# Will this change to a Trainium2 kernel pass its check?

The kernel runs 3 model parts in a row (swinl, vae, smol135) on the 8 cores of one Trainium2 chip. It is written with Tile and Bass and kept as a source tree under src/, which a build step joins into one file. The check builds it, runs it in the instruction-level simulator with the race detector on, and compares the outputs with a reference. The source before the change passes.

## The change

~~~diff
--- a/src/schedule.py
+++ b/src/schedule.py
@@ -112,22 +112,23 @@
     cache.rotations(k)
     cache.blanks(k)
     keys.drain()
-    busy(4)
+    for o in range(v_config.KT):
+        v_qkv.own_queries(k, o)
+    busy(2)
     tail.combine(k, busy)
     k.step("m_pre")
     s_store.store(k, rows)
     fetch()
 GAPS = dict(
-    projected=(1, 2),
+    projected=(0, 3),
     selected=(0, 1),
-    turned=(1, 1),
-    scored=(2, 2),
-    weighted=(0, 2),
-    valued=(2, 4),
+    turned=(0, 2),
+    scored=(2, 3),
+    weighted=(0, 0),
     sent=(5, 2),
-    summed=(3, 0),
-    hidden=(2, 0),
-    parted=(3, 0),
+    summed=(1, 1),
+    hidden=(0, 2),
+    parted=(7, 0),
 )
 def smol(k):
     work = Filler({name: pieces for name, (pieces, _) in GAPS.items()})
@@ -140,9 +141,11 @@
     k.step("m_attn")
     cache.pad_scores(k)
     m_attend.scores(k, gap)
-    m_attend.values(k, gap)
-    gap("valued")
+    m_attend.turn(k)
     m_attend.shares(k)
+    gap("weighted")
+    m_attend.values(k)
+    m_attend.spread_shares(k)
     m_attend.mix(k)
     k.nc.scalar.preload_act_table_set("silu_and_others")
     gap("sent")
--- a/src/smol/attend.py
+++ b/src/smol/attend.py
@@ -17,12 +17,13 @@
     nc.vector.tensor_reduce(out=m[:, 0:1], in_=flat[:, 0:COLS], axis=AX.X, op=ALU.max, negate=True)
     gap("scored")
     nc.scalar.activation(out=p[:], in_=flat[:, 0:COLS], func=FN.Exp, bias=m[:, 0:1], accum_out=m[:, 1:2])
-def values(k, gap):
-    nc, p, pT, turn, acc, v = k.nc, k.sb("m_p"), k.sb("m_pT"), k.ps("m_pTp"), k.ps("m_s")[:, 0, : SEQ * KV * DH], k.sb("m_v")
+def turn(k):
+    nc, acc = k.nc, k.ps("m_pTp")
     for j in range(6):
-        nc.tensor.transpose(turn[:, j, :], p[:, j * 128 : (j + 1) * 128], k.sb("eye")[:])
-    nc.vector.tensor_copy(out=pT[:], in_=turn[:])
-    gap("weighted")
+        nc.tensor.transpose(acc[:, j, :], k.sb("m_p")[:, j * 128 : (j + 1) * 128], k.sb("eye")[:])
+    nc.vector.tensor_copy(out=k.sb("m_pT")[:], in_=acc[:])
+def values(k):
+    nc, pT, acc, v = k.nc, k.sb("m_pT"), k.ps("m_s")[:, 0, : SEQ * KV * DH], k.sb("m_v")
     out = acc.rearrange("p (i e) -> p i e", e=DH)
     for c in range(4):
         parts, tiles = slice(32 * c, 32 * c + 32), class_tiles(c)
@@ -45,8 +46,9 @@
     nc.vector.tensor_reduce(out=small[:, 32:64], in_=across(wl), axis=AX.X, op=ALU.add)
     nc.vector.reciprocal(out=small[:, 64:96], in_=small[:, 32:64])
     nc.vector.tensor_tensor(out=d, in0=w, in1=small[:, 64:96].unsqueeze(1).to_broadcast([1, 4, 32]), op=ALU.mult)
-    back = k.ps("m_few")[:, 256:257]
-    nc.tensor.matmul(back, lhsT=side[:, 2, :], rhs=one[0:1, 0:1], start=True, stop=True)
+def spread_shares(k):
+    nc, back = k.nc, k.ps("m_few")[:, 256:257]
+    nc.tensor.matmul(back, lhsT=k.sb("m_side")[:, 2, :], rhs=k.sb("eye32")[0:1, 0:1], start=True, stop=True)
     nc.vector.tensor_scalar(out=k.sb("m_weight")[:], in0=k.sb("m_stack")[:], scalar1=back, scalar2=None, op0=ALU.mult)
 def mix(k):
     nc, acc, pv, w, out = k.nc, k.ps("m_few")[:, 288 : 288 + 2 * SEQ * G].rearrange("p (b s g) -> p b s g", b=SEQ, s=2), k.sb("m_pv"), k.sb("m_weight"), k.sb("m_mix")
--- a/src/vae/own.py
+++ b/src/vae/own.py
@@ -17,7 +17,7 @@
         copies_at(k, range(IN), [ks, *vs])
     return fetch
 def pieces(k):
-    out = [lambda o=o: qkv.own_queries(k, o) for o in range(KT)]
+    out = []
     for i in range(2):
         out += [lambda i=i, j=j: _products(k, i, j) for j in range(2)]
         out += [lambda i=i: _maximum(k, i), lambda i=i: _weights(k, i), lambda i=i: _scale(k, i), lambda i=i: _turn(k, i)]
--- a/src/vae/plan.py
+++ b/src/vae/plan.py
@@ -49,7 +49,7 @@
     ]
 def own_plan():
     return [
-        sb("v_q", [PARTS, KT, N], "m_in", "v_own"),
+        sb("v_q", [PARTS, KT, N], "v_tail", "v_own"),
         sb("v_k", [PARTS, KT, N], "v_gn3", "v_own"),
         sb("v_v", [TILE, 2, CH], "v_gn3", "v_own"),
         sb("v_ks", [PARTS, IN, KT, N], "v_conv1", "v_own"),
@@ -62,7 +62,7 @@
         sb("v_y", [TILE, 2, CH], "m_in", "v_own"),
         ps("v_s", [TILE, 2, 512], "m_in", "v_own"),
         ps("v_pTp", [TILE, 1024], "m_in", "v_own", BF),
-        ps("v_wide", [PARTS, 512], "m_in", "v_own"),
+        ps("v_wide", [PARTS, 512], "v_tail", "v_own"),
     ]
 def plan():
     out = COLS.plan("s_begin", "v_gn1", "v_own")
~~~

## Review

Nothing has been printed beyond the change itself. The change moves own_queries into the schedule before tail.combine, splits values into turn and values, and lengthens two tile lifetimes. How does src/schedule.py order the phases, the Filler and the gaps around the changed lines?

~~~text
$ cat -n src/schedule.py | sed -n '60,139p'
60	    k.step("s_mlp")
61	    loads_ahead(k, stream)
62	    s_mlp.run(k)
63	def loads_ahead(k, stream):
64	    m_plan.COLS.blank(k)
65	    stream.run(v_plan.loads(k))
66	    stream.run(m_plan.COLS.loads(k))
67	    stream.run(m_plan.weight_loads(k))
68	    stream.run(m_plan.key_loads(k, range(2)))
69	    consts.build_group_mean(k, v_config.CH // v_config.GROUPS, v_config.ROWS / v_config.N)
70	    v_norm.blank(k)
71	    tail.key_mask(k)
72	def vae(k, stream):
73	    keys = Filler()
74	    keys.add(*(lambda i=i: cache.turn_keys(k, i) for i in range(PAIRS)))
75	    def more_keys():
76	        stream.hold()
77	        stream.run(m_plan.key_loads(k, range(2, PAIRS)))
78	    def all_values():
79	        stream.hold()
80	        stream.run(m_plan.value_loads(k))
81	    def busy(count=8):
82	        consts.warm(k, k.ps("v_warm")[:], count)
83	    k.step("v_gn1")
84	    v_norm.take_over(k, k.sb("s_yT"))
85	    v_norm.first_send(k)
86	    v_plan.COLS.turn(k)
87	    conv.bias(k)
88	    for i in range(2):
89	        s_store.turn(k, i)
90	    m_plan.COLS.turn(k)
91	    v_norm.first(k, more_keys, busy)
92	    rows = s_store.send(k)
93	    k.step("v_conv1")
94	    conv.first(k)
95	    v_norm.second_send(k)
96	    v_qkv.blank(k, "v_ks")
97	    keys.run(2)
98	    v_norm.second(k, all_values, busy)
99	    k.step("v_conv2")
100	    conv.second(k)
101	    v_norm.third_send(k)
102	    k.nc.scalar.preload_act_table_set("natural_log_exp_and_others")
103	    v_qkv.blank(k, "v_vs")
104	    keys.run(2)
105	    k.step("v_gn3")
106	    v_norm.third(k, busy)
107	    v_qkv.keys_values(k)
108	    k.step("v_tail")
109	    v_qkv.tail_queries(k)
110	    tail.part(k)
111	    fetch = own.spread(k)
112	    cache.rotations(k)
113	    cache.blanks(k)
114	    keys.drain()
115	    busy(4)
116	    tail.combine(k, busy)
117	    k.step("m_pre")
118	    s_store.store(k, rows)
119	    fetch()
120	GAPS = dict(
121	    projected=(1, 2),
122	    selected=(0, 1),
123	    turned=(1, 1),
124	    scored=(2, 2),
125	    weighted=(0, 2),
126	    valued=(2, 4),
127	    sent=(5, 2),
128	    summed=(3, 0),
129	    hidden=(2, 0),
130	    parted=(3, 0),
131	)
132	def smol(k):
133	    work = Filler({name: pieces for name, (pieces, _) in GAPS.items()})
134	    work.add(*own.pieces(k))
135	    def gap(name):
136	        work.gap(name)
137	        consts.warm(k, k.ps("v_pTp").bitcast(F32), GAPS[name][1])
138	    k.step("m_in")
139	    m_qkv.run(k, gap)
~~~

These lines put own.spread, cache.rotations, cache.blanks and keys.drain ahead of the new own_queries place in v_tail, with fetch() after it in m_pre. Where are Filler, step, sb, ps, warm and own_queries defined in src?

~~~text
$ grep -rnE 'class |STEPS|def (warm|own_queries|all_buffers|sb|ps|blank|spread|combine|part|tail_queries|busy|step)\b' src
src/swinl/mlp.py:6:STEPS = HT // STEP
src/swinl/mlp.py:35:    for s in range(STEPS):
src/swinl/mlp.py:36:        if s + 1 < STEPS:
src/swinl/mlp.py:38:        if s == STEPS - 1:
src/swinl/attention.py:5:STEPS = {SECOND: "s_attn", UNITS + 1: "s_last", UNITS + 3: "s_end"}
src/swinl/attention.py:22:        if s in STEPS:
src/swinl/attention.py:23:            k.step(STEPS[s])
src/vae/norm.py:48:def blank(k):
src/vae/tail.py:11:def part(k):
src/vae/tail.py:27:def combine(k, busy):
src/vae/own.py:8:def spread(k):
src/vae/qkv.py:24:def tail_queries(k):
src/vae/qkv.py:27:def own_queries(k, o):
src/vae/qkv.py:29:def blank(k, name):
src/schedule.py:27:STEPS = (
src/schedule.py:34:def all_buffers():
src/schedule.py:81:    def busy(count=8):
src/schedule.py:159:    arena = Arena(STEPS, all_buffers())
src/common/filler.py:1:class Filler:
src/common/base.py:14:class Kit:
src/common/base.py:18:    def sb(self, name):
src/common/base.py:20:    def ps(self, name):
src/common/base.py:22:    def step(self, name):
src/common/arena.py:6:class Buf:
src/common/arena.py:11:class Bank(Buf):
src/common/arena.py:35:class Arena:
src/common/arena.py:48:    def step(self, name):
src/common/arena.py:66:def sb(name, shape, first, last, dtype=BF):
src/common/arena.py:68:def ps(name, shape, first, last, dtype=F32, at=None):
src/common/stream.py:3:class Load:
src/common/stream.py:8:class Stream:
src/common/consts.py:36:def warm(k, acc, count):
src/common/vectors.py:4:class Columns:
src/common/vectors.py:19:    def blank(self, k):
src/common/exchange.py:32:class Parcel:
src/build.py:43:class Module:
src/build.py:112:            self.edit(n.lineno, line.index(n.name.encode(), line.index(b"class " if isinstance(n, ast.ClassDef) else b"def ", n.col_offset) + 4), n.name, self.prefix + n.name)
~~~

The grep placed Arena at src/common/arena.py line 35, STEPS at src/schedule.py line 27 and own_queries at src/vae/qkv.py line 27. How does Arena place SBUF and PSUM tiles, and when does it open and release them?

~~~text
$ cat -n src/common/arena.py | sed -n '1,75p'
1	from math import prod
2	from src.common.base import BF, F32, size_of
3	SBUF_BYTES = 204 * 1024
4	BANK_BYTES = 2048
5	BANKS = 8
6	class Buf:
7	    space, unit = "sbuf", 64
8	    def __init__(self, name, shape, dtype, first, last):
9	        self.name, self.shape, self.dtype, self.first, self.last = name, list(shape), dtype, first, last
10	        self.units = -(-prod(self.shape[1:]) * size_of(dtype) // self.unit)
11	class Bank(Buf):
12	    space, unit = "psum", BANK_BYTES
13	    def __init__(self, name, shape, dtype, first, last, at=None):
14	        super().__init__(name, shape, dtype, first, last)
15	        self.at = at
16	def first_fit(bufs, span, limit):
17	    placed = []
18	    hand = [b for b in bufs if getattr(b, "at", None) is not None]
19	    rest = sorted((b for b in bufs if b not in hand), key=lambda b: -b.units * (1 + span(b)[1] - span(b)[0]))
20	    start = {}
21	    for b in hand + rest:
22	        lo, hi = span(b)
23	        busy = sorted((s, s + n) for s, n, l, h in placed if l <= hi and lo <= h)
24	        at = getattr(b, "at", None)
25	        if at is None:
26	            at = 0
27	            for s, e in busy:
28	                if s - at >= b.units:
29	                    break
30	                at = max(at, e)
31	        assert at + b.units <= limit, f"{b.name}: no room ({at + b.units} of {limit} units)"
32	        placed.append((at, b.units, lo, hi))
33	        start[b.name] = at
34	    return start
35	class Arena:
36	    def __init__(self, steps, bufs):
37	        self.order, self.now = {s: i for i, s in enumerate(steps)}, 0
38	        span = self.span
39	        self.bufs = {b.name: b for b in bufs}
40	        assert len(self.bufs) == len(bufs), [b.name for b in bufs if self.bufs[b.name] is not b]
41	        sb = [b for b in bufs if b.space == "sbuf"]
42	        self.start = first_fit(sb, span, SBUF_BYTES // Buf.unit)
43	        self.start |= first_fit([b for b in bufs if b.space == "psum"], span, BANKS)
44	        self.high = max(self.start[b.name] + b.units for b in sb) * Buf.unit
45	        self.tiles, self.pools = {}, {}
46	    def span(self, b):
47	        return self.order[b.first], self.order[b.last]
48	    def step(self, name):
49	        assert self.order[name] >= self.now, name
50	        self.now = self.order[name]
51	    def open(self, tc, stack):
52	        self.pools["sbuf"] = stack.enter_context(tc.sbuf_pool(name="arena", bufs=1))
53	        self.pools["psum"] = stack.enter_context(tc.psum_pool(name="banks", bufs=1))
54	    def _tile(self, name, space):
55	        b = self.bufs[name]
56	        first, last = self.span(b)
57	        assert b.space == space and first <= self.now <= last, f"{name} in step {list(self.order)[self.now]}"
58	        if name not in self.tiles:
59	            at = self.start[name] * b.unit
60	            self.tiles[name] = self.pools[space].tile(b.shape, b.dtype, name=name, offset=at)
61	        return self.tiles[name]
62	    def sbuf(self, name):
63	        return self._tile(name, "sbuf")
64	    def psum(self, name):
65	        return self._tile(name, "psum")
66	def sb(name, shape, first, last, dtype=BF):
67	    return Buf(name, shape, dtype, first, last)
68	def ps(name, shape, first, last, dtype=F32, at=None):
69	    return Bank(name, shape, dtype, first, last, at)
~~~

The grep gave src/vae/qkv.py lines 24 to 29 for tail_queries, own_queries and blank. Which weights, inputs and PSUM accumulators does own_queries use, and which engines write and read them?

~~~text
$ cat -n src/vae/qkv.py | sed -n '1,60p'
1	from src.common.base import ALU, FN
2	from src.vae.config import KT, N, SCALE, TILE
3	from src.vae.plan import COLS
4	def _channel(k, w, h, o, out):
5	    for t in range(KT):
6	        k.nc.tensor.matmul(out, lhsT=w[:, t, o * 128 : (o + 1) * 128], rhs=h[:, t, :], start=t == 0, stop=t == KT - 1)
7	def keys_values(k):
8	    nc, h, keys = k.nc, k.sb("v_h3"), k.sb("v_k")
9	    kp, vp = k.ps("v_kp"), k.ps("v_vp")
10	    at = lambda o: kp[:, o // 2, (o % 2) * N : (o % 2 + 1) * N]
11	    for o in range(KT):
12	        _channel(k, k.sb("v_wk"), h, o, at(o))
13	    for o in range(KT):
14	        out = keys[:, o, :]
15	        nc.scalar.activation(out=out, in_=at(o), func=FN.Identity, bias=COLS.col(k, "vae_b_k", o))
16	    for i in range(2):
17	        for t in range(KT):
18	            nc.tensor.matmul(vp[:, i, :], lhsT=h[:, t, i * TILE : (i + 1) * TILE], rhs=k.sb("v_wv")[:, t, :], start=t == 0, stop=t == KT - 1)
19	        nc.vector.tensor_copy(out=k.sb("v_v")[:, i, :], in_=vp[:, i, :])
20	def _queries(k, h, o, acc, out):
21	    _channel(k, k.sb("v_wq"), h, o, acc)
22	    bias = COLS.col(k, "vae_b_q", o)
23	    k.nc.vector.tensor_scalar(out=out[:, o, :], in0=acc, scalar1=bias, scalar2=SCALE, op0=ALU.add, op1=ALU.mult)
24	def tail_queries(k):
25	    for o in range(KT):
26	        _queries(k, k.sb("v_h3t"), o, k.ps("v_qtp")[:, 0, o, :], k.sb("v_qt"))
27	def own_queries(k, o):
28	    _queries(k, k.sb("v_h3"), o, k.ps("v_wide")[:, (o % 2) * N : (o % 2 + 1) * N], k.sb("v_q"))
29	def blank(k, name):
30	    k.nc.vector.memset(k.sb(name)[:], 0.0)
~~~

The lifetimes of v_q and v_wide move from m_in to v_tail in src/vae/plan.py. Which other tiles does that file declare, with which shapes, first and last steps, and fixed positions?

~~~text
$ cat -n src/vae/plan.py | sed -n '1,80p'
1	from src.common.arena import ps, sb
2	from src.common.base import BF, F32, PARTS
3	from src.common.stream import Load
4	from src.common.vectors import Columns
5	from src.vae.config import CH, HALO, IN, KT, N, ROWS, TAIL, TILE
6	VECTORS = ("g_r1", "b_r1", "b_c1c", "time", "g_r2", "b_r2", "b_c2c", "g_at", "b_at", "b_q", "b_k", "b_v", "b_o")
7	COLS = Columns("v", [(f"vae_{n}", 128) for n in VECTORS], {f"vae_{n}": CH for n in VECTORS})
8	def norm_plan():
9	    return [
10	        sb("v_bn", [PARTS, KT, 6], "v_gn1", "v_gn3", F32),
11	        sb("v_mv", [PARTS, KT], "v_gn1", "v_gn3", F32),
12	        sb("v_send1", [PARTS, 16], "v_gn1", "v_gn1", F32),
13	        sb("v_recv1", [PARTS, 10, 16], "s_begin", "v_gn1", F32),
14	        sb("v_send2", [PARTS, 8], "v_conv1", "v_conv1", F32),
15	        sb("v_recv2", [PARTS, 8, 8], "s_begin", "v_conv1", F32),
16	        sb("v_send3", [PARTS, 8 + KT * TAIL], "v_conv2", "v_gn3", F32),
17	        sb("v_recv3", [PARTS, 8, 8 + KT * TAIL], "s_begin", "v_tail", F32),
18	        sb("v_sum", [PARTS, 8], "v_gn1", "v_gn3", F32),
19	        sb("v_coef", [PARTS, 5, KT], "v_gn1", "v_gn3", F32),
20	        ps("v_mean", [PARTS, 8], "v_gn1", "v_gn3"),
21	        ps("v_warm", [PARTS, 512], "v_gn1", "v_tail"),
22	    ]
23	def conv_plan():
24	    return [
25	        sb("v_x", [PARTS, KT, N + 2 * HALO], "v_gn1", "v_conv2"),
26	        sb("v_h1", [PARTS, KT, N + 4], "v_gn1", "v_conv1"),
27	        sb("v_bias1", [PARTS, KT], "v_gn1", "v_conv1", F32),
28	        sb("v_y1", [PARTS, KT, N + 2], "v_conv1", "v_conv2", F32),
29	        sb("v_h2", [PARTS, KT, N + 2], "v_conv1", "v_conv2"),
30	        sb("v_x3", [PARTS, KT, N], "v_conv2", "v_own", F32),
31	    ] + [ps(f"v_c{i}_{o}", [PARTS, 256], f"v_conv{i}", f"v_conv{i}") for i in (1, 2) for o in range(KT)]
32	def tail_plan():
33	    return [
34	        sb("v_h3t", [PARTS, KT, TAIL], "v_gn3", "v_tail"),
35	        sb("v_qt", [PARTS, KT, TAIL], "v_tail", "v_tail"),
36	        sb("v_keymask", [1, N], "s_begin", "v_tail"),
37	        sb("v_pt", [TAIL, N], "v_tail", "v_tail"),
38	        sb("v_ptT", [TILE, 2, TAIL], "v_tail", "v_tail"),
39	        sb("v_part", [TAIL, CH // 2 + 2], "v_tail", "v_tail", F32),
40	        sb("v_parts", [TAIL, 8, CH // 2 + 2], "s_begin", "v_tail", F32),
41	        sb("v_share", [TAIL, 4, IN], "v_tail", "v_tail", F32),
42	        sb("v_diag", [TAIL, IN, TAIL], "v_tail", "v_tail"),
43	        sb("v_mixt", [PARTS, KT, TAIL], "v_tail", "v_tail"),
44	        sb("v_yt", [PARTS, KT, TAIL], "v_tail", "m_in"),
45	        ps("v_qtp", [PARTS, 3, KT, TAIL], "v_tail", "v_tail"),
46	        ps("v_st", [TAIL, N], "v_tail", "v_tail"),
47	        ps("v_ptp", [TILE, 2, TAIL], "v_tail", "v_tail", BF),
48	        ps("v_ot", [TAIL, CH], "v_tail", "v_tail"),
49	    ]
50	def own_plan():
51	    return [
52	        sb("v_q", [PARTS, KT, N], "m_in", "v_own"),
53	        sb("v_k", [PARTS, KT, N], "v_gn3", "v_own"),
54	        sb("v_v", [TILE, 2, CH], "v_gn3", "v_own"),
55	        sb("v_ks", [PARTS, IN, KT, N], "v_conv1", "v_own"),
56	        sb("v_vs", [TILE, IN, 2, CH], "v_conv1", "v_own"),
57	        sb("v_p", [TILE, 2, ROWS], "m_in", "v_own"),
58	        sb("v_soft", [TILE, 2, 3], "m_in", "v_own", F32),
59	        sb("v_pT", [TILE, 2 * IN, N], "m_in", "v_own"),
60	        sb("v_mixT", [PARTS, KT, N], "m_in", "v_own"),
61	        sb("v_yT", [PARTS, KT, N], "m_in", "v_own"),
62	        sb("v_y", [TILE, 2, CH], "m_in", "v_own"),
63	        ps("v_s", [TILE, 2, 512], "m_in", "v_own"),
64	        ps("v_pTp", [TILE, 1024], "m_in", "v_own", BF),
65	        ps("v_wide", [PARTS, 512], "m_in", "v_own"),
66	    ]
67	def plan():
68	    out = COLS.plan("s_begin", "v_gn1", "v_own")
69	    out += [sb(f"v_wc{i}", [PARTS, 3, KT, CH], "s_begin" if i == 1 else "s_mlp", f"v_conv{i}") for i in (1, 2)]
70	    out += [sb(f"v_w{n}", [PARTS, KT, CH], "s_mlp", "v_own" if n in "qo" else "v_gn3") for n in "qkvo"]
71	    out += [sb("v_h3", [PARTS, KT, N], "v_gn3", "v_own"), ps("v_kp", [PARTS, 2, 512], "v_gn3", "v_gn3"), ps("v_vp", [TILE, 2, CH], "v_gn3", "v_gn3")]
72	    return out + norm_plan() + conv_plan() + tail_plan() + own_plan()
73	def _tall(src):
74	    return src.rearrange("(t p) c -> p t c", p=PARTS)
75	def _conv(k, i):
76	    return Load(f"v_wc{i}", [(k.sb(f"v_wc{i}")[:, j], _tall(k.ins[f"vae_w_c{i}"][j])) for j in range(3)])
77	def first_loads(k):
78	    return [*COLS.loads(k), _conv(k, 1)]
79	def loads(k):
80	    return [_conv(k, 2)] + [Load(f"v_w{n}", [(k.sb(f"v_w{n}")[:], _tall(k.ins[f"vae_w_{n}"]))]) for n in "kvqo"]
~~~

Arena places tiles with fixed positions first, sorts the rest by size times lifetime and places them first-fit; own_queries uses v_wq, v_h3, v_wide and v_q. Hazards: (a) banks in v_tail overflow or shift; (b) shared SBUF bytes shift; (c) v_wide halves overwritten early. The step order is still missing. What is the order of STEPS and which plans does all_buffers join in src/schedule.py?

~~~text
$ cat -n src/schedule.py | sed -n '1,60p'
1	from contextlib import ExitStack
2	import numpy as np
3	from src.common import consts
4	from src.common.arena import Arena
5	from src.common.base import CORES, F32, Kit
6	from src.common.filler import Filler
7	from src.common.stream import Stream
8	from src.common.stream import plan as stream_plan
9	from src.smol import attend as m_attend
10	from src.smol import cache
11	from src.smol import config as m_config
12	from src.smol import mlp as m_mlp
13	from src.smol import plan as m_plan
14	from src.smol import qkv as m_qkv
15	from src.swinl import attention, mix, proj
16	from src.swinl import mlp as s_mlp
17	from src.swinl import norm as s_norm
18	from src.swinl import plan as s_plan
19	from src.swinl import qkv as s_qkv
20	from src.swinl import store as s_store
21	from src.swinl.config import GROUPS
22	from src.vae import config as v_config
23	from src.vae import conv, own, tail
24	from src.vae import norm as v_norm
25	from src.vae import plan as v_plan
26	from src.vae import qkv as v_qkv
27	STEPS = (
28	    *("s_begin", "s_norm", "s_qkv", "s_attn", "s_last", "s_end", "s_swap", "s_mlp"),
29	    *("v_gn1", "v_conv1", "v_conv2", "v_gn3", "v_tail"),
30	    *("m_pre", "m_in", "m_attn", "m_mlp", "v_own"),
31	)
32	EDGES = np.array([[r > 0, r < v_config.IN - 1] for r in range(CORES)], np.float32)
33	PAIRS = m_config.SEQ * m_config.KV
34	def all_buffers():
35	    return consts.plan("s_begin", "v_own") + stream_plan("s_begin", "v_own") + s_plan.plan() + v_plan.plan() + m_plan.plan()
36	def prepare(k, stream):
37	    s_plan.COLS.blank(k)
38	    stream.run(s_plan.first_loads(k))
39	    consts.build(k)
40	    consts.warm(k, k.ps("s_warm")[:], 30)
41	    k.nc.scalar.preload_act_table_set("natural_log_exp_and_others")
42	    s_qkv.prepare(k)
43	    stream.run(s_plan.attention_loads(k))
44	    consts.build_edge(k, k.nc.inline_tensor(EDGES, name="edges"))
45	    s_plan.own_rows(k)
46	    stream.run(s_plan.mlp_loads(k))
47	    stream.run(v_plan.first_loads(k))
48	def swinl(k, stream):
49	    k.step("s_norm")
50	    s_norm.run(k)
51	    attention.run(k)
52	    mix.swap(k)
53	    k.step("s_swap")
54	    for i in range(2):
55	        proj.mine(k, i, [GROUPS - 1])
56	    consts.warm(k, k.ps("s_warm2")[:], 8)
57	    proj.theirs(k)
58	    consts.warm(k, k.ps("s_warm2")[:], 16)
59	    proj.norm(k, stream.hold)
60	    k.step("s_mlp")
~~~

The STEPS order has v_tail, m_pre and m_in in sequence, and v_wide and v_q now open two steps earlier. Which PSUM and SBUF tiles does src/smol/plan.py declare for v_tail and m_pre?

~~~text
$ cat -n src/smol/plan.py | sed -n '1,80p'
1	from src.common.arena import ps, sb
2	from src.common.base import BF, F32, PARTS, SHARD
3	from src.common.stream import Load
4	from src.common.vectors import Columns
5	from src.smol.config import CH, COLS as WIDTH, DH, G, HC, HP, KT, KV, PAIRS, QKV, SEQ, TILES, TOK
6	COLS = Columns(
7	    "m",
8	    [("smol135_g_a", 128), ("smol135_g_m", 128), ("smol135_cos", 32), ("smol135_sin", 32)],
9	    {"smol135_g_a": CH, "smol135_g_m": CH, "smol135_cos": 32, "smol135_sin": 32},
10	    twice=("smol135_cos", "smol135_sin"),
11	)
12	def shards():
13	    cache = {f"smol135_{n}_past": (SHARD, None, None, None) for n in "kv"}
14	    return cache | {f"smol135_w_{n}": (None, SHARD) for n in ("gate", "up")} | {"smol135_w_down": (SHARD, None)}
15	def plan():
16	    pairs = SEQ * KV
17	    out = COLS.plan("s_mlp", "v_gn1", "m_mlp")
18	    out += [
19	        sb("m_wqkv", [PARTS, KT, QKV], "s_mlp", "m_in"),
20	        sb("m_wo", [PARTS, 2, G, CH], "s_mlp", "m_mlp"),
21	        sb("m_wgu", [PARTS, KT, 2 * HC], "s_mlp", "m_mlp"),
22	        sb("m_wd", [HP, 2, CH], "s_mlp", "m_mlp"),
23	        *[sb(f"m_k{i}", [PARTS, TILES, DH], "s_mlp", "m_pre") for i in range(pairs)],
24	        sb("m_kT", [PARTS, pairs, PAIRS * 128], "v_gn1", "m_attn"),
25	        sb("m_knew", [PARTS, pairs], "v_gn1", "m_attn"),
26	        sb("m_v", [PARTS, pairs, TILES, DH], "s_mlp", "m_attn"),
27	        sb("m_rot", [DH, 2, DH], "v_gn1", "m_in"),
28	        sb("m_sel", [TOK, SEQ], "v_gn1", "m_in"),
29	        sb("m_stack", [PARTS, 32], "v_gn1", "m_attn"),
30	        sb("m_q", [PARTS, pairs, 64], "v_gn1", "m_attn"),
31	        sb("m_vnew", [PARTS, pairs * DH], "v_gn1", "m_attn"),
32	        sb("m_xg", [PARTS, KT, TOK], "m_in", "m_in"),
33	        sb("m_sq", [PARTS, 4, TOK], "m_in", "m_in"),
34	        sb("m_rms", [TOK, 4], "m_in", "m_mlp", F32),
35	        sb("m_x", [TOK, CH], "m_in", "m_mlp"),
36	        sb("m_qkv", [TOK, QKV], "m_in", "m_in"),
37	        sb("m_own", [DH, 12, SEQ], "m_in", "m_in"),
38	        sb("m_p", [PARTS, WIDTH], "m_attn", "m_attn"),
39	        sb("m_pT", [PARTS, 6, 128], "m_attn", "m_attn"),
40	        sb("m_max", [PARTS, 4], "m_attn", "m_attn", F32),
41	        sb("m_side", [1, 8, 128], "m_attn", "m_attn", F32),
42	        sb("m_weight", [PARTS, 32], "m_attn", "m_attn"),
43	        sb("m_pv", [PARTS, pairs * DH], "m_attn", "m_attn"),
44	        sb("m_mix", [PARTS, SEQ, 2, G], "v_gn1", "m_mlp"),
45	        sb("m_mixes", [PARTS, 8, 2 * SEQ * G], "v_gn1", "m_mlp"),
46	        sb("m_mid", [TOK, CH], "m_mlp", "m_mlp", F32),
47	        sb("m_midb", [TOK, CH], "m_mlp", "m_mlp"),
48	        sb("m_junk", [TOK, CH], "m_mlp", "m_mlp"),
49	        sb("m_midT", [PARTS, KT, TOK], "m_mlp", "m_mlp"),
50	        sb("m_gate", [TOK, HC], "m_mlp", "m_mlp", F32),
51	        sb("m_hid", [TOK, HC], "m_mlp", "m_mlp"),
52	        sb("m_hidT", [HP, 2, TOK], "m_mlp", "m_mlp"),
53	        sb("m_part", [PARTS, KT * TOK], "v_gn1", "m_mlp", F32),
54	        sb("m_parts", [PARTS, 8, KT * TOK], "v_gn1", "m_mlp", F32),
55	        sb("m_sum", [PARTS, KT, TOK], "m_mlp", "m_mlp", F32),
56	        sb("m_out", [TOK, CH], "m_mlp", "m_mlp"),
57	        *[ps(f"m_kTp{i}", [PARTS, 4, 128], "v_gn1", "m_pre", BF) for i in range(2)],
58	        ps("m_xp", [TOK, 512], "m_in", "m_in", BF),
59	        ps("m_qkvp", [TOK, 2, 512], "m_in", "m_in"),
60	        ps("m_small", [PARTS, 512], "m_in", "m_in"),
61	        ps("m_s", [PARTS, 2, 512], "m_attn", "m_attn"),
62	        ps("m_pTp", [PARTS, 6, 128], "m_attn", "m_attn", BF),
63	        ps("m_few", [PARTS, 512], "m_attn", "m_attn"),
64	        ps("m_o", [TOK, 2, 512], "m_mlp", "m_mlp"),
65	        ps("m_turn2", [PARTS, 8, TOK], "m_mlp", "m_mlp", BF),
66	        ps("m_mid2", [PARTS, 512], "m_mlp", "m_mlp"),
67	    ]
68	    return out
69	def _tall(out, src):
70	    return [(out[:, 0:4], src[0:512, :].rearrange("(t p) c -> p t c", p=PARTS)), (out[:64, 4], src[512:576, :])]
71	def weight_loads(k):
72	    ins, at, copies = k.ins, 0, []
73	    for n in "qkv":
74	        w = ins[f"smol135_w_{n}"]
75	        copies += _tall(k.sb("m_wqkv")[:, :, at : at + w.shape[1]], w)
76	        at += w.shape[1]
77	    out = [Load("m_wqkv", copies)]
78	    src = ins["smol135_w_o"].rearrange("(h g e) c -> h e g c", h=KV, g=G)
79	    out.append(Load("m_wo", [(k.sb("m_wo")[lo : lo + 64, s], src[i]) for i, (lo, s) in enumerate(((0, 0), (64, 0), (0, 1)))]))
80	    gu = k.sb("m_wgu")
~~~

v_tail would hold eight PSUM tiles with v_wide, so bank sizes decide hazard (a). What are TAIL, KT, N and CH in src/vae/config.py?

~~~text
$ cat -n src/vae/config.py | sed -n '1,40p'
1	ROWS, CH, GROUPS = 768, 512, 32
2	EPS, SCALE = 1e-6, 0.044194174
3	N = 160
4	TILE = 80
5	IN = 5
6	LAST = ROWS - (IN - 1) * N
7	KT = CH // 128
8	TAIL = 16
9	HALO = 2
10	LOWEST = -3.0e38
11	def key_tiles():
12	    return [(r, i, min(TILE, (LAST if r == IN - 1 else N) - i * TILE)) for r in range(IN) for i in range(2)]
~~~

TAIL is 16 and KT is 4, so v_qtp takes 3*4*16*4 = 768 bytes, one bank, and v_tail holds v_wide, v_warm, v_qtp, v_st, v_ptp, v_ot and two m_kTp tiles: eight single banks. The SBUF first-fit of hazard (b), which can move tiles placed after v_q, also needs the tiles of src/swinl/plan.py. Which SBUF tiles does that file place, with which shapes and steps?

~~~text
$ cat -n src/swinl/plan.py | sed -n '1,75p'
1	from concourse import bass
2	from src.common.arena import ps, sb
3	from src.common.base import BF, F32, PARTS
4	from src.common.stream import Load
5	from src.common.vectors import Columns
6	from src.swinl.config import CG, CH, CM, GROUPS, HANKEL, HANKEL_FIRST, HID, HT, KT, OWN, PER, PIECE, ROW_TILES, SPLIT, TILE, WIN
7	COLS = Columns(
8	    "s",
9	    [("swinl_g_a", 128), ("swinl_b_a", 128), ("swinl_g_m", 128), ("swinl_b_m", 128), ("swinl_b_up", 128), ("swinl_b_down", 128)]
10	    + [("swinl_b_q", CG), ("swinl_b_k", CG)],
11	    dict.fromkeys(("swinl_g_a", "swinl_b_a", "swinl_g_m", "swinl_b_m", "swinl_b_down"), CH)
12	    | {"swinl_b_up": HID, "swinl_b_q": CM, "swinl_b_k": CM},
13	)
14	def shards():
15	    heads = {f"swinl_w_{n}": (None, "hbm") for n in "qkv"} | {f"swinl_b_{n}": ("hbm",) for n in "qkv"}
16	    return heads | {"swinl_x": (("core_a", "core_b"), None), "swinl_pos_bias": ("hbm", None)}
17	def plan():
18	    tiles = len(ROW_TILES)
19	    out = COLS.plan("s_begin", "s_norm", "s_mlp")
20	    out += [
21	        *[sb(f"s_x{i}", [PARTS, CH], "s_begin", "s_norm") for i in range(tiles)],
22	        sb("s_xn", [PARTS, tiles, CH], "s_norm", "s_norm"),
23	        sb("s_stats", [PARTS, tiles, 2, 6], "s_norm", "s_norm", F32),
24	        sb("s_mv", [PARTS, tiles, 3], "s_norm", "s_norm", F32),
25	        sb("s_hT", [PARTS, KT, WIN], "s_norm", "s_qkv"),
26	        *[sb(f"s_w{n}", [PARTS, KT, CM], "s_begin", "s_qkv") for n in "qkv"],
27	        sb("s_bqs", [CG, GROUPS], "s_norm", "s_qkv", F32),
28	        sb("s_bv", [PARTS, CM], "s_begin", "s_qkv"),
29	        sb("s_pick", [2 * PER, PER], "s_begin", "s_end"),
30	        sb("s_q", [PARTS, GROUPS, WIN], "s_begin", "s_end"),
31	        sb("s_k", [PARTS, GROUPS, PER, WIN], "s_begin", "s_end"),
32	        sb("s_v", [PARTS, tiles, CM], "s_qkv", "s_end"),
33	        *[sb(f"s_hankel{g}", [PARTS, PER, HANKEL], "s_begin", "s_end") for g in range(GROUPS)],
34	        sb("s_sum", [PARTS, WIN], "s_qkv", "s_end"),
35	        sb("s_max", [PARTS, 3, PER], "s_qkv", "s_end", F32),
36	        sb("s_parts", [PARTS, 3, 2 * PER], "s_qkv", "s_end"),
37	        sb("s_rden", [CG, WIN], "s_attn", "s_end", F32),
38	        sb("s_send", [CG, GROUPS, OWN], "s_attn", "s_swap"),
39	        sb("s_mine", [CG, GROUPS, OWN], "s_attn", "s_swap"),
40	        sb("s_theirs0", [CG, GROUPS - 1, OWN], "s_norm", "s_swap"),
41	        sb("s_theirs1", [CG, 1, OWN], "s_norm", "s_swap"),
42	        *[sb(f"s_wo{i}", [CG, GROUPS, CH], "s_begin", "s_swap") for i in range(2)],
43	        *[sb(f"s_own{i}", [TILE, CH], "s_begin", "s_swap") for i in range(2)],
44	        sb("s_bo", [1, CH], "s_begin", "s_swap"),
45	        sb("s_midb", [TILE, 2, CH], "s_swap", "s_mlp"),
46	        sb("s_midn", [TILE, 2, CH], "s_swap", "s_swap"),
47	        sb("s_stats2", [TILE, 2, 2, 6], "s_swap", "s_swap", F32),
48	        sb("s_mv2", [TILE, 2, 4], "s_swap", "s_swap", F32),
49	        sb("s_h2", [PARTS, KT, OWN], "s_swap", "s_mlp"),
50	        *[sb(f"s_wup{i}", [PARTS, KT, PIECE * 128], "s_begin", "s_mlp") for i in range(HT // PIECE)],
51	        *[sb(f"s_wdown{i}", [PARTS, PIECE, CH], "s_begin", "s_mlp") for i in range(HT // PIECE)],
52	        sb("s_hid", [PARTS, HT, OWN], "s_mlp", "s_mlp"),
53	        sb("s_yT", [PARTS, KT, OWN], "s_mlp", "v_gn1"),
54	        sb("s_y", [TILE, 2, CH], "v_gn1", "v_conv1"),
55	        ps("s_warm", [PARTS, 512], "s_begin", "s_norm"),
56	        ps("s_warm2", [PARTS, 512], "s_swap", "s_swap"),
57	        ps("s_turn0", [PARTS, 3, WIN], "s_norm", "s_norm", BF),
58	        ps("s_turn1", [PARTS, 3, WIN], "s_norm", "s_norm", BF),
59	        *[ps(f"s_qk{i}", [CG, WIN], "s_qkv", "s_qkv") for i in range(3)],
60	        ps("s_vp", [PARTS, CM], "s_qkv", "s_qkv"),
61	        ps("s_mixp", [CG, WIN], "s_attn", "s_end", at=6),
62	        ps("s_den", [PARTS, WIN], "s_qkv", "s_end", at=7),
63	        *[ps(f"s_turn2{i}", [PARTS, KT // 2, OWN], "s_swap", "s_swap", BF) for i in range(2)],
64	        ps("s_down", [PARTS, 2, 512], "s_mlp", "s_mlp"),
65	        ps("s_yturn", [TILE, KT, PARTS], "v_gn1", "v_gn1", BF),
66	    ]
67	    out += [ps(f"s_s{i}", [PARTS, WIN], "s_qkv", "s_attn", at=i) for i in range(3)]
68	    out += [ps(f"s_sT{i}", [PARTS, SPLIT], "s_attn", "s_end" if i else "s_last", at=3 + i) for i in range(3)]
69	    out += [ps(f"s_up{i}", [PARTS, 512], "s_mlp", "s_mlp") for i in range(4)]
70	    out += [sb(f"s_p{i}", [PARTS, PER, WIN], "s_attn", "s_end") for i in range(3)]
71	    out += [ps("s_o0", [TILE, 2, 512], "s_last", "s_swap", at=0), ps("s_o1", [TILE, 2, 512], "s_end", "s_swap", at=2)]
72	    return out
73	def first_loads(k):
74	    out = [Load(f"s_x{i}", [(k.sb(f"s_x{i}")[:rn], k.ins["swinl_x"][r0 : r0 + rn, :])]) for i, (r0, rn) in enumerate(ROW_TILES)]
75	    out += COLS.loads(k, "scalar")
~~~

Arena passes offsets to pool.tile, and hazard (b) rests on how the library treats a new tile whose bytes overlap an older one. Which lib files handle the offset of a tile and its overlap with earlier tiles?

~~~text
$ grep -rnE 'offset.*(overlap|alias)|overlap.*(tile|offset|slot|releas)|offset: int \| None|manual_schedule' lib/concourse
(library or docs, not printed)
~~~

The grep put a comment on allocation in lib/concourse/tile_autobufs.py near line 3791. What orders a tile's first access against the release of a tile that lay on the same bytes?

~~~text
$ cat -n lib/concourse/tile_autobufs.py | sed -n '3770,3845p'
(library or docs, not printed)
~~~

A shifted address likely keeps its wait. Working first-fit by size times lifetime puts v_q at units 1319 to 1339, over s_y of v_gn1 to v_conv1. Which lines use s_y, and is the last one ahead of v_tail?

~~~text
$ grep -rnE '"s_y"|def send|def store|to_root\(|"v_recv3"|"v_parts"' src
src/swinl/plan.py:54:        sb("s_y", [TILE, 2, CH], "v_gn1", "v_conv1"),
src/swinl/store.py:8:    nc.scalar.copy(out=k.sb("s_y")[:, i, :], in_=acc[:].rearrange("p c n -> p (c n)"))
src/swinl/store.py:9:def send(k):
src/swinl/store.py:11:    k.nc.sync.dma_start(out=parcel.mine[0, :].rearrange("(i p c) -> p i c", i=2, p=TILE), in_=k.sb("s_y")[:])
src/swinl/store.py:12:    to_root(k, parcel)
src/swinl/store.py:14:def store(k, parcel):
src/vae/norm.py:80:    nc, send, recv, x = k.nc, k.sb("v_send3"), k.sb("v_recv3"), k.sb("v_x3")
src/vae/norm.py:86:    coefficients(k, k.sb("v_recv3")[:, :IN, 0:8], "vae_g_at", "vae_b_at", log_root, busy=busy)
src/vae/norm.py:95:    return k.sb("v_recv3")[:, IN - 1, 8:].rearrange("p (t n) -> p t n", t=KT)
src/vae/tail.py:26:    gather(k, k.sb("v_parts")[:], out[:])
src/vae/tail.py:28:    nc, parts, share, diag = k.nc, k.sb("v_parts"), k.sb("v_share"), k.sb("v_diag")
src/vae/plan.py:17:        sb("v_recv3", [PARTS, 8, 8 + KT * TAIL], "s_begin", "v_tail", F32),
src/vae/plan.py:40:        sb("v_parts", [TAIL, 8, CH // 2 + 2], "s_begin", "v_tail", F32),
src/vae/own.py:75:def send(k):
src/vae/own.py:78:    to_root(k, parcel, range(IN))
src/vae/own.py:80:def store(k, parcel):
src/common/exchange.py:61:def to_root(k, parcel, ranks=range(CORES)):
~~~

The s_y grep showed its uses in src/swinl/store.py lines 8 and 11 alone; src/schedule.py emits send at line 92, ahead of v_tail, so reuse of those bytes likely waits for that DMA. Hazards left open: engine order under manual_schedule and the barrier semaphores of collectives, neither read in the library. The question for the check is whether the changed kernel passes.

## Verdict

1. The change emits own_queries in v_tail, opens v_q and v_wide there, splits values and shares, and regroups the gaps.
2. PSUM: v_tail holds v_wide, v_warm, v_qtp (3*4*16*4 = 768 bytes), v_st, v_ptp, v_ot and two m_kTp: eight single banks of eight, so by count they fit.
3. SBUF: first-fit worked by hand puts v_q at units 1319 to 1339, over s_y. s_y is last read by the DMA in src/swinl/store.py line 11, emitted at src/schedule.py line 92. Writers of the new tile likely wait for that release. The s_mlp peak lies in tiles placed independently of v_q, likely below 3264 units.
4. Data: v_h3, v_wq and v_q live to v_own. Each v_wide half is read by DVE or ScalarE before the next use of that half.
5. Attention: m_pTp, m_s and m_few are separate tiles; turn precedes values, shares precedes spread_shares, and both precede mix.
6. Open: manual_schedule engine order and collective barrier semaphores were not read. The heaviest risk is memory placement, which comes out clean.

Forecast: passes.

## The check

~~~text
tile_stack_swinl_vae_smol135.py: 33 modules, 1637 lines
Relative error of output 0 in the simulator: 4.280e-03
Relative error of output 1 in the simulator: 4.730e-03
Relative error of output 2 in the simulator: 5.632e-03
1 passed
~~~

## What the pass rests on

The verdict run passed with relative errors 4.280e-03, 4.730e-03 and 5.632e-03. The choice to test is that v_wide gets a bank apart from v_qtp, whose acc is written in combine after own_queries. What do the library and its stubs say when a tile with a given offset meets one that is not yet released?

~~~text
$ grep -rnE 'deadlocked waiting for tile slot|waiting for tile slot|live tiles overlap|# .*offset=.*(tile|release|slot)' lib/concourse
(library or docs, not printed)
~~~

The grep result on slot waits is taken together with this read. An earlier grep put the offset parameter of tile in lib/concourse/tile_rust.pyi at line 128. What do the comments there say of two tiles at overlapping offsets?

~~~text
$ cat -n lib/concourse/tile_rust.pyi | sed -n '85,150p'
(library or docs, not printed)
~~~

The grep showed just the live-overlap message of tile_autobufs.py line 3614, and the stub says nothing of overlapping offsets. First-fit by hand gives v_wide of m_in bank 3, after v_s 0, m_kTp0 0, m_kTp1 1, v_warm 2, v_mean 3 and v_pTp 2, and gives v_qtp bank 3 too. Does the build wait for ever on that bank?

The v_tail start of v_wide in src/vae/plan.py guards its own PSUM bank while own_queries runs between tail_queries and combine. With m_in as the start, and without the lower bound of the Arena assertion, first_fit puts v_wide and v_qtp both on bank 3. v_wide then needs the release of v_qtp, whose last uses stand in combine, behind the own_queries matmuls on the same PE. Likely neither can go first, so the build should find a deadlock of tile slots.

~~~diff
--- a/src/common/arena.py
+++ b/src/common/arena.py
@@ -54,7 +54,7 @@
     def _tile(self, name, space):
         b = self.bufs[name]
         first, last = self.span(b)
-        assert b.space == space and first <= self.now <= last, f"{name} in step {list(self.order)[self.now]}"
+        assert b.space == space and self.now <= last, f"{name} in step {list(self.order)[self.now]}"
         if name not in self.tiles:
             at = self.start[name] * b.unit
             self.tiles[name] = self.pools[space].tile(b.shape, b.dtype, name=name, offset=at)
--- a/src/vae/plan.py
+++ b/src/vae/plan.py
@@ -62,7 +62,7 @@
         sb("v_y", [TILE, 2, CH], "m_in", "v_own"),
         ps("v_s", [TILE, 2, 512], "m_in", "v_own"),
         ps("v_pTp", [TILE, 1024], "m_in", "v_own", BF),
-        ps("v_wide", [PARTS, 512], "v_tail", "v_own"),
+        ps("v_wide", [PARTS, 512], "m_in", "v_own"),
     ]
 def plan():
     out = COLS.plan("s_begin", "v_gn1", "v_own")
~~~

Deadlock at the build: Tile's scheduler likely reports core 0 waiting for a tile slot of v_wide or for the release of v_qtp, and the simulator does not start.

~~~text
tile_stack_swinl_vae_smol135.py: 33 modules, 1637 lines
E   concourse.bass_interp.DeadlockException: Deadlock detected!
E   Tile v_wide_5347 (needed by I-5349, InstMatmult from src/vae/qkv.py:6) is waiting for a slot of tag 'offset=6144 bytes=2048 bufs=1 align_bytes=32' of pool 'banks' (bufs=1); all of that tag's slots are held by v_qtp_4410.
E   If the tiles on a line above must be live at the same time, raise bufs= for their tag or give some of them another tag.
E   If tiles on the same bytes must be live at the same time, give one of them other bytes, for example with offset= or a larger ring window.
Core 0 deadlocked waiting for tile slot v_wide_5347 (space=PSUM, bytes=262144, tag=Some("offset=6144 bytes=2048 bufs=1 align_bytes=32_banks_98")) in I-5349
(cores stuck: [0]; every core's waits and its program are in check.log)
1 failed
~~~

## Why

The changed kernel emits own_queries in v_tail, between tail_queries and combine, and src/vae/plan.py lets v_wide start at v_tail. The spans of v_wide and v_qtp then both hold v_tail, so first_fit in src/common/arena.py gives them different banks. The breaking run set the start back to m_in and dropped the lower bound of the Arena assertion; Tile's scheduler stopped at the build, because v_wide waited for the slot at offset 6144 that v_qtp held. That run bears out the bank choice alone: no run isolates the new place of v_q, the regrouped gaps or the split of values and shares. In these runs and the source before, v_wide held where its span covered its steps of use, and failed where it was used in v_tail on a bank that v_qtp still held.

Read before the verdict: src/schedule.py:60-139, src/common/arena.py:1-75, src/vae/qkv.py:1-60, src/vae/plan.py:1-80, src/schedule.py:1-60, src/smol/plan.py:1-80, src/vae/config.py:1-40, src/swinl/plan.py:1-75, lib/concourse/tile_autobufs.py:3770-3845.
